# Will this change to a Trainium2 kernel pass its check?

The kernel runs 3 model parts in a row (bertl, mixerl, mpt1b) on the 8 cores of one Trainium2 chip. It is written with Tile and Bass and kept as a source tree under src/, which a build step joins into one file. The check builds it, runs it in the instruction-level simulator with the race detector on, and compares the outputs with a reference. The source before the change passes.

## The change

~~~diff
--- a/src/schedule.py
+++ b/src/schedule.py
@@ -64,6 +64,12 @@
         residual.keep(k, "A")
         warm(k, 12, 0)
         link.landed(first)
+        px = k.tc.alloc_semaphore("probe")
+        with k.tc.tile_critical(name="probe", done={(px, 1): []}):
+            for sem in (link.cc.sems[0].sem, link.cc.sems[1].sem):
+                for c in range(2, 17, 2):
+                    k.nc.sync.wait_ge(sem, c)
+            k.nc.sync.nop().then_inc(px, 1)
         link.gather(a["allxA1"][:], a["x1TA"][:, 1], "R p k t -> S p R k t", hold=True)
         for m in range(3):
             up(k, "wu", "allxA0", "hidA0", m, "bertl")
~~~

## Review

The diff adds a critical section in src/schedule.py near line 64 that waits on two semaphores of link.cc for values 2 to 16 and then increments a new semaphore. This look, from the hunk, asks what stands around the insertion and where link and first come from.

~~~text
$ cat -n src/schedule.py | sed -n '35,95p'
35	        bertl_loads.own_rows(k)
36	        bertl_loads.rest(k)
37	        bertl_loads.vectors(k, "vecs1", mixerl.VECS)
38	        mixerl_loads.weights(k)
39	        k.pid = tc.nc.sync.partition_id()
40	        first_link(k)
41	        second_link(k)
42	        third_link(k)
43	        fourth_link(k)
44	def up(k, w, x, hid, m, layer):
45	    k.stream.drip()
46	    cols, col = ("cols0", bertl.COL["b_up"]) if layer == "bertl" else ("cols1", mixerl.COL["b_c0up"])
47	    mlp.up(k, k.a[w], k.a[x], k.a[hid], m, k.a[cols], col)
48	def down(k, w, hid, j, part):
49	    k.stream.drip()
50	    mlp.down(k, k.a[w], k.a[hid], j, k.a[part])
51	def send_part(k, link, dst, src):
52	    link.scatter(k.a[dst][:], k.a[src][:], "R (S q) n -> S (R q) n", S=8)
53	def first_link(k):
54	    a = k.a
55	    with Link(k, "attention", 4, [a[n][:] for n in ("recvA", "recvB", "allxA0", "allxA1")]) as link:
56	        group_a(k)
57	        link.scatter(a["recvA"][:], a["mixA"][:], "R p S t -> S p R t")
58	        warm(k, 8, 3)
59	        outproj.project_a(k)
60	        group_b(k, lambda k: outproj.flip(k, "A"))
61	        first = link.gather(a["allxA0"][:], a["x1TA"][:, 0], "R p k t -> S p R k t", hold=None)
62	        link.scatter(a["recvB"][:], a["mixB"][:], "R p S t -> S p R t")
63	        k.nc.scalar.preload_act_table_set("gelu_apprx_tanh_and_others")
64	        residual.keep(k, "A")
65	        warm(k, 12, 0)
66	        link.landed(first)
67	        link.gather(a["allxA1"][:], a["x1TA"][:, 1], "R p k t -> S p R k t", hold=True)
68	        for m in range(3):
69	            up(k, "wu", "allxA0", "hidA0", m, "bertl")
70	        outproj.project_b(k)
71	        up(k, "wu", "allxA0", "hidA0", 3, "bertl")
72	def second_link(k):
73	    a = k.a
74	    outs = [a[n][:] for n in ("allxB", *(f"rp{j}" for j in range(6)), "ht", "ot")]
75	    with Link(k, "tokens", 10, [*outs, k.every[0][0:768, :]]) as link:
76	        mpt1b_loads.up(k)
77	        for j in range(6):
78	            for m in range(2 * j, 2 * j + 2) if j < 2 else ():
79	                up(k, "wu", "allxA1", "hidA1", m, "bertl")
80	            if j == 1:
81	                outproj.flip_b(k)
82	                link.gather(a["allxB"][:], a["x1TB"][:], "R p k t -> S p R k t")
83	                consts.columns(k, "vecs1", "cols1", 6)
84	                consts.selectors(k)
85	                residual.keep(k, "B")
86	            down(k, "wd", f"hidA{j // 3}", j % 3, f"part{j}")
87	            send_part(k, link, f"rp{j}", f"part{j}")
88	        up(k, "wu", "allxB", "hidB", 0, "bertl")
89	        for tiles in ([0, 1, 2, 3], [4], [5]):
90	            secondnorm.add_up(k, "A", tiles)
91	        secondnorm.second_norm(k, "A")
92	        tokennorm.norm(k)
93	        link.scatter(a["ht"][:], a["h"][:], "R (j q) (S c) -> S (R q) j c", S=8, q=16)
94	        for m in range(1, 4):
95	            up(k, "wu", "allxB", "hidB", m, "bertl")
~~~

Lines 53 to 66 show link as a Link with four slots and first as the hold=None gather; they do not show where Link comes from. This look, from the name Link at line 55, asks which file defines it, its cc object, landed, and every place that names sems.

~~~text
$ grep -rnE 'class Link|def landed|\bsems\b|\.cc\b|class .*(Coll|Exchange)|import.*Link|alloc_semaphore|tile_critical' src
src/schedule.py:10:from src.common.exchange import Link
src/schedule.py:26:    k.sems, k.stream = Sems(tc), stream.Stream(k)
src/common/section.py:20:        self.sets = [{n: tc.alloc_semaphore(f"{n}_{i}") for n in names} for i in range(3)]
src/common/section.py:29:        nc, sems = self.k.nc, self.k.sems.take()
src/common/section.py:30:        self.pe = Line(self, nc.tensor, sems["pe"])
src/common/section.py:31:        self.act = Line(self, nc.scalar, sems["act"])
src/common/section.py:32:        self.dve = Line(self, nc.vector, sems["dve"])
src/common/section.py:33:        self.pool = Line(self, nc.gpsimd, sems["pool"])
src/common/section.py:36:        self.guard = self.k.tc.tile_critical(name=self.name, done=self.done)
src/common/ctx.py:11:        self.a = self.sems = self.stream = self.pid = self.s = None
src/common/home.py:11:            link.cc.remote_dma(dst(rank), src, remote_sem=sem, pid=peer.peer_pid, routing_id=peer.peer_routing_id, dma_engine_mask=peer.peer_dma_mask)
src/common/home.py:14:            link.cc.wait_inc(sem, total, acquire=[dst(r) for r in range(1, CORES)])
src/common/stream.py:5:        self.rings = {n: [k.tc.alloc_semaphore(f"load{n}_{i}") for i in range(n)] for n in (HEAD, DRIP)}
src/common/stream.py:7:        self.soft = k.tc.alloc_semaphore("load_soft")
src/common/stream.py:8:        self.gate_sem, self.gates = k.tc.alloc_semaphore("gate"), 0
src/common/stream.py:20:        with k.tc.tile_critical(name=f"load{self.n}", done={(sem, 16 * len(parts)): [tensor[:]]}):
src/common/stream.py:25:        with self.k.tc.tile_critical(name=f"load{self.n}", done={(self.soft, 16): [t[:] for t in tensors]}):
src/common/stream.py:36:        with k.tc.tile_critical(name=f"load{self.n}", done=done):
src/common/stream.py:54:            with k.tc.tile_critical(name=f"load{self.n}", done={(sem, 16): [tensor[:]]}):
src/common/exchange.py:2:class Link:
src/common/exchange.py:5:        self.guard = k.tc.collective(replica_groups=layout.GROUPS, shared_outs=outs, sems=sends)
src/common/exchange.py:7:        self.cc = self.guard.__enter__()
src/common/exchange.py:11:        assert exc[0] or self.n == len(self.cc.sems), (self.name, self.n)
src/common/exchange.py:15:        return self.cc.sems[self.n - 1]
src/common/exchange.py:18:        inc = self.cc.remote_dma_broadcast_einops(out, in_, remote_sem=sem, **word)
src/common/exchange.py:20:            self.cc.wait_inc(sem, inc, acquire=[out], block_collective=hold)
src/common/exchange.py:22:    def landed(self, send):
src/common/exchange.py:24:        self.cc.wait_inc(sem, inc, acquire=[out], block_collective=True)
~~~

The grep placed Link in src/common/exchange.py, with its collective at line 5 and waits at lines 20 and 24; line 15 returns the next slot of cc.sems. This look, following that, asks which slot scatter A and gather A0 take, and what hold=None and landed do.

~~~text
$ cat -n src/common/exchange.py | sed -n '1,45p'
1	from src.common import layout
2	class Link:
3	    def __init__(self, k, name, sends, outs):
4	        self.k, self.name, self.n = k, name, 0
5	        self.guard = k.tc.collective(replica_groups=layout.GROUPS, shared_outs=outs, sems=sends)
6	    def __enter__(self):
7	        self.cc = self.guard.__enter__()
8	        self.k.link = self
9	        return self
10	    def __exit__(self, *exc):
11	        assert exc[0] or self.n == len(self.cc.sems), (self.name, self.n)
12	        return self.guard.__exit__(*exc)
13	    def take(self):
14	        self.n += 1
15	        return self.cc.sems[self.n - 1]
16	    def _send(self, out, in_, hold, **word):
17	        sem = self.take()
18	        inc = self.cc.remote_dma_broadcast_einops(out, in_, remote_sem=sem, **word)
19	        if hold is not None:
20	            self.cc.wait_inc(sem, inc, acquire=[out], block_collective=hold)
21	        return sem, inc, out
22	    def landed(self, send):
23	        sem, inc, out = send
24	        self.cc.wait_inc(sem, inc, acquire=[out], block_collective=True)
25	    def scatter(self, out, in_, pattern, hold=False, **sizes):
26	        return self._send(out, in_, hold, rearrange=pattern, sizes=sizes or None)
27	    def gather(self, out, in_, pattern, hold=False, **sizes):
28	        return self._send(out, in_, hold, repeat=pattern, sizes=sizes or None)
~~~

Lines 13 to 20 give, by call order, sems[0] to scatter recvA and sems[1] to gather allxA0. Candidate hazards: a total below 16, a partial count that several senders can meet, a value cleared or reused, and sync queue blocking. This look asks where remote_dma_broadcast_einops and wait_inc are defined.

~~~text
$ grep -rnE 'def (remote_dma_broadcast_einops|remote_dma_broadcast|wait_inc|collective|tile_critical)\b|class .*Collective|[Ss]emaphore.*[Rr]ace|ambiguous' lib/concourse
(library or docs, not printed)
~~~

The grep pointed to lib/concourse/race_detector.pyi line 42 for the race class, and to lib/concourse/tile.py lines 727 and 952 for wait_inc and the broadcast. This look asks what wait_inc emits, on which engines, and what it says of counts and clears.

~~~text
$ cat -n lib/concourse/tile.py | sed -n '725,804p'
(library or docs, not printed)
~~~

The same grep pointed to lib/concourse/tile.py line 952 for remote_dma_broadcast_einops, which src/common/exchange.py line 18 calls. This look asks how much each sender adds to the remote semaphore, and what total the call returns as inc.

~~~text
$ cat -n lib/concourse/tile.py | sed -n '952,1031p'
(library or docs, not printed)
~~~

lib/concourse/tile.py lines 797 to 802 trace wait_inc on a slot on gpsimd; the docstring (lines 745 to 747) has Pool itself wait there if block_collective is true, and by default the marker itself is not executed. Lines 988 to 1009 return remote_sem_inc() without its number. This look, from that name and the race class, asks where the number and the rule for partial counts are stated.

~~~text
$ grep -rnE 'remote_sem_inc\(|SemaphoreRace\b|semaphore race|partial (count|sum|total)|intermediate (value|count)|different increments|which increments?' lib/concourse
(library or docs, not printed)
~~~

That output did not state the number: lib/concourse/mybir.pyi lines 1175 and 1192 hold only signatures, lib/concourse/race_detector.pyi line 42 only a class. This look asks what docs/ says about counts short of the total, and the increment each sender's broadcast makes.

~~~text
$ grep -rnE 'SemaphoreRace|[Ss]emaphore race|race detector|remote_sem|wait_ge|each (peer|sender|core).*(adds|increment)|unordered increments' docs
(library or docs, not printed)
~~~

The docs lines did not state an increment per sender; docs/trainium-docs/engines/04-gpsimd-engine.md line 367 sends the reader to the call's own docstring, and the earlier grep placed one `def` of the call at lib/concourse/bass_core_rust.pyi line 284. This look asks what increments a broadcast makes and by whom.

~~~text
$ cat -n lib/concourse/bass_core_rust.pyi | sed -n '284,363p'
(library or docs, not printed)
~~~

Those lines were signatures, so the increment per sender stays unread. Open are the partial counts, an end value below 16, values left over or cleared, and the sync engine blocking loads. This look, from the wait loop in the diff, asks what the library states on waits that racing increments can meet.

~~~text
$ grep -rnE '(sem|wait|count|increment|signal).{0,90}\b(race|races|racy|RaceDetector|race detector)\b|\b(races|race|race detector)\b.{0,90}(sem|wait|increment|arrival)' lib/concourse
(library or docs, not printed)
~~~

The grep pointed to lib/concourse/kernels/custom_comms/integration.py line 438, a docstring line on the race detector rejecting signals, twelve lines under a remote_sem_inc() use at line 426; no hit gave a rule for partial counts. This look asks what that code says the detector needs to know of waits on such semaphores.

~~~text
$ cat -n lib/concourse/kernels/custom_comms/integration.py | sed -n '405,456p'
(library or docs, not printed)
~~~

Lines 434 to 439 of integration.py speak of the barrier semaphores of rdh_group_entry: unless what follows keeps a core in the section until its whole group has passed the hook, the detector refuses the next signal on them. Partial counts are not named there. This look goes to the section rules the earlier grep pointed to in docs/trainium-docs/programming-models/02-tile.md lines 130 to 162, asking how Tile orders waits on unlisted semaphores.

~~~text
$ cat -n docs/trainium-docs/programming-models/02-tile.md | sed -n '112,176p'
(library or docs, not printed)
~~~

02-tile.md lines 120 to 176 showed that done= removes the default entry wait (lines 159 and 160 name cases that still wait or drain), that Tile then orders an instruction of the body behind earlier accesses to its own tensors, and that increments from other cores are the kernel's to order, with a handshake in the body; raw waits on a collective's slots are not named there. The sender increment and the detector's rule for partial counts stay unread. Does the detector accept the stepped waits?

## Verdict

1. The change puts sync waits for 2, 4, up to 16 on link.cc.sems[0] and sems[1]. By src/schedule.py lines 57 and 61 and src/common/exchange.py lines 13 to 20, these belong to scatter recvA and gather allxA0.
2. Before, the arrivals were announced by wait_inc with the inc that the broadcast returned (exchange.py lines 18 to 24); lib/concourse/tile.py lines 797 to 802 trace those announcements on gpsimd. Those announcements remain, so no memory access loses its wait; the section names no tile.
3. Partial counts: the slots gain increments from peers' sends (tile.py lines 737 to 738). No line read orders one peer's arrival before another's, so a wait for 2 can likely be met by different increments. This weighs most. The detector's rule was not read; a semaphore race is likely.
4. Reuse: tile.py lines 759 to 764 speak of later ready signals, on the announced slot or with the collective's token, that wait for the announced count. No line read lists raw sync waits there, so a later increment or clear may also be unordered with them. Open.
5. Blocking: done= lists no tile, and 02-tile.md line 153 orders by tensors, so no tensor keeps the section behind sync loads that the sends need. A total under 16 would hang. Both stay open because the schedule and the increment were not read; a deadlock is less likely than step 3.

Forecast: semaphore race.

## The check

~~~text
tile_stack_bertl_mixerl_mpt1b.py: 41 modules, 1377 lines
E   concourse.bass_interp.WorkerRaceCondition: Worker process crashed during simulation: 4 (exit code 1), 5 (exit code 1), 7 (exit code 1)
E   Worker 4 raised bass_rust.SemaphoreRace: SP (I-1233) waits for semaphore $129 collective_0_88 >= 2, which can be met by core 6 (I-1049) (incremented it to 2) and also by core 3 (I-1049) (incremented it to 6): on hardware the wait may pass after either.
E   (The other workers' errors are in this exception's `raised`, and on stderr.)
1 failed
~~~

## Finding the cause

The detector refused the stepped waits: core 3's SP instruction I-1233 waits for collective_0_88 >= 2, which core 6 (to 2) and core 3 (to 6) can both meet. Workers 5 and 7 also raised; their text is not shown. This look asks what check.log says of all three and of the counts.

~~~text
$ grep -rnE 'SemaphoreRace|collective_0_|incremented it' check.log
29:bass_rust.SemaphoreRace: SP (I-1233) waits for semaphore $129 collective_0_88 >= 2, which can be met by core 6 (I-1049) (incremented it to 2) and also by core 4 (I-1049) (incremented it to 4): on hardware the wait may pass after either.
43:bass_rust.SemaphoreRace: SP (I-1233) waits for semaphore $129 collective_0_88 >= 2, which can be met by core 6 (I-1049) (incremented it to 2) and also by core 4 (I-1049) (incremented it to 4): on hardware the wait may pass after either.
57:bass_rust.SemaphoreRace: SP (I-1233) waits for semaphore $129 collective_0_88 >= 2, which can be met by core 6 (I-1049) (incremented it to 2) and also by core 3 (I-1049) (incremented it to 6): on hardware the wait may pass after either.
72:E   Worker 4 raised bass_rust.SemaphoreRace: SP (I-1233) waits for semaphore $129 collective_0_88 >= 2, which can be met by core 6 (I-1049) (incremented it to 2) and also by core 3 (I-1049) (incremented it to 6): on hardware the wait may pass after either.
~~~

All printed errors name the wait >= 2 on collective_0_88, with core 6 at 2, core 4 at 4 and core 3 at 6; the final count is not shown. A wait for the whole sum would need the slot's later life to be known. This look asks where tile.py allocates, resets or reuses the slots.

~~~text
$ grep -rnE 'collective_(\{|[a-z_]*sem)|sem_clear|collective_wait_slots|KeptSemaphore\b.*:|_get_or_alloc_collective|CollectiveSemaphoreHandle\(|monotonic' lib/concourse/tile.py
(library or docs, not printed)
~~~

The grep pointed to tile.py lines 2112 to 2124 for the slot ring, 1478 for a default count of 8, and 2425 to 2490 for ready signals that take wait_slots. This look, following those, asks what the ready signal of a later collective waits for before the slots are used again.

~~~text
$ cat -n lib/concourse/tile.py | sed -n '2418,2497p'
(library or docs, not printed)
~~~

The other place the same grep pointed to is tile.py around lines 2112 to 2151, the ring of slots. This look asks whether four and then ten slots, as src/schedule.py lines 55 and 75 ask for, come from a ring that hands out the same semaphores again.

~~~text
$ cat -n lib/concourse/tile.py | sed -n '2100,2160p'
(library or docs, not printed)
~~~

The comment at tile.py lines 2422 to 2424 has a collective's ready signal held until the arrivals announced so far are in, both on its own slots and on those of the collective before it under the same key, settled ones apart; lines 2112 to 2128 show a ring of collective_sem_count slots, handed out in turn. A raw sync wait is not named there. This look asks the ring size the kernel sets, and the slots each Link takes.

~~~text
$ grep -rnE 'collective_sem_count|Link\(k|TileContext\(|tc\.collective\(' src
src/schedule.py:55:    with Link(k, "attention", 4, [a[n][:] for n in ("recvA", "recvB", "allxA0", "allxA1")]) as link:
src/schedule.py:81:    with Link(k, "tokens", 10, [*outs, k.every[0][0:768, :]]) as link:
src/schedule.py:117:    with Link(k, "channels", 13, [a[n][:] for n in outs]) as link:
src/schedule.py:159:    with Link(k, "mpt", 18, [a[f"prp{i}"][:] for i in range(8)] + every) as link:
src/common/exchange.py:5:        self.guard = k.tc.collective(replica_groups=layout.GROUPS, shared_outs=outs, sems=sends)
~~~

The lines give slot counts 4, 10, 13 and 18, and show no ring size set in src, so slots are likely taken again. This look, from CollectiveSemaphoreHandle in bass_primitives_rust.pyi and the base method take_collective_slots, asks whether a slot's value is reset between collectives.

~~~text
$ grep -rnE 'take_collective_slots|class CollectiveSemaphoreHandle|[Cc]ollective.{0,60}(reset|cleared|zeroed|decrement|cumulative|subtract|baseline)|slots?.{0,50}(reset|cleared|cumulative|never reset|counts? on)|collective_sem_count' lib/concourse
(library or docs, not printed)
~~~

The grep pointed to lib/concourse/tile_rust.pyi lines 484 to 486, a comment that gives the ring a default of 8 or the largest count taken, and showed no reset; an earlier grep, for class names, had placed the class text at tile.py line 603. This look asks whether the class text states how slot counts carry over.

~~~text
$ cat -n lib/concourse/tile.py | sed -n '603,682p'
(library or docs, not printed)
~~~

The class text answers that a ready signal waits by value for the announced arrivals of the slots it takes and of the previous collective with its token (on trn2 also of some earlier ones), settled ones apart; raw sync waits are not named. src/common/exchange.py lines 21, 26 and 28 hand the broadcast's inc back. Does one wait per slot for inc remove the ambiguity and still run?

The detector names SP instruction I-1233, the wait for collective_0_88 >= 2, which core 6, core 4 or core 3 can meet. The loop `for c in range(2, 17, 2)` in src/schedule.py sets it off: it waits for 2, 4 and so on up to 16 on a slot. Each core sends to that slot through the broadcast at src/common/exchange.py line 18, and the printed values 2, 4 and 6 would fit an increment of 2 from each, which the messages do not state. By the detector's text, more than one sender can meet the wait for 2. The full sum differs: a part of the arrivals cannot reach it. That sum is the inc returned at line 21.

~~~diff
--- a/src/schedule.py
+++ b/src/schedule.py
@@ -54,7 +54,7 @@
     a = k.a
     with Link(k, "attention", 4, [a[n][:] for n in ("recvA", "recvB", "allxA0", "allxA1")]) as link:
         group_a(k)
-        link.scatter(a["recvA"][:], a["mixA"][:], "R p S t -> S p R t")
+        mixed = link.scatter(a["recvA"][:], a["mixA"][:], "R p S t -> S p R t")
         warm(k, 8, 3)
         outproj.project_a(k)
         group_b(k, lambda k: outproj.flip(k, "A"))
@@ -66,9 +66,8 @@
         link.landed(first)
         px = k.tc.alloc_semaphore("probe")
         with k.tc.tile_critical(name="probe", done={(px, 1): []}):
-            for sem in (link.cc.sems[0].sem, link.cc.sems[1].sem):
-                for c in range(2, 17, 2):
-                    k.nc.sync.wait_ge(sem, c)
+            for slot, inc, _ in (mixed, first):
+                k.nc.sync.wait_ge(slot.sem, inc)
             k.nc.sync.nop().then_inc(px, 1)
         link.gather(a["allxA1"][:], a["x1TA"][:, 1], "R p k t -> S p R k t", hold=True)
         for m in range(3):
~~~

The semaphore race on collective_0_88 should be gone and the check will likely pass, because each sync wait now needs every arrival on its slot. The remaining risk is a clash of the sync waits with later increments on the same slots, which would again read as a SemaphoreRace.

~~~text
tile_stack_bertl_mixerl_mpt1b.py: 41 modules, 1376 lines
Relative error of output 0 in the simulator: 3.098e-03
Relative error of output 1 in the simulator: 4.709e-03
Relative error of output 2 in the simulator: 5.436e-03
1 passed
~~~

The fix was run again with one part left out at a time (lines of the changed kernel):
- src/schedule.py:57: needed; without it: E   NameError: name 'mixed' is not defined
- src/schedule.py:69: needed; without it: E   concourse.bass_interp.WorkerRaceCondition: Worker process crashed during simulation: 4 (exit code 1), 6 (exit code 1)

## Why

The section added in src/schedule.py made the sync engine wait for 2, 4 and so on up to 16 on two slots of link.cc, those of scatter recvA and gather allxA0. The run stopped with SemaphoreRace: the wait of SP instruction I-1233 for collective_0_88 >= 2 could be met by core 6 (to 2) and also by core 4 (to 4) or core 3 (to 6). That slot is likely recvA's, first in the loop; the later counts and the other slot were not tested apart. With one wait per slot for the returned inc, the check passed; with the part at line 69 left out, a WorkerRaceCondition came back, its details not printed.

In these runs, sync waits stepping through partial counts of arrivals from several cores failed, while waiting for the whole returned inc held.

Read before the verdict: src/schedule.py:35-95, src/common/exchange.py:1-45, lib/concourse/tile.py:725-804, lib/concourse/tile.py:952-1031, lib/concourse/bass_core_rust.pyi:284-363, lib/concourse/kernels/custom_comms/integration.py:405-456, docs/trainium-docs/programming-models/02-tile.md:112-176.
